# Will this change to a Trainium2 kernel pass its check?

The kernel runs 3 model parts in a row (gptneo, yuan, nllbd) on the 8 cores of one Trainium2 chip. It is written with Tile and Bass and kept as a source tree under src/, which a build step joins into one file. The check builds it, runs it in the instruction-level simulator with the race detector on, and compares the outputs with a reference. The source before the change passes.

## The change

~~~diff
--- a/src/common/arena.py
+++ b/src/common/arena.py
@@ -91,7 +91,7 @@
 }
 SBUF = REGIONS | GPTNEO | YUAN | NLLBD | KEPT
 PSUM = {
-    "vec_p": (0, (96,), BF),
+    "vec_p": (7, (96,), BF),
     "cs_p": (7, (128,), F32),
     **{f"t{i}": (i, (4, 128), BF) for i in range(4)},
     **{f"g_dn{i}": (i, (2, 256), F32) for i in range(4)},
--- a/src/common/vectors.py
+++ b/src/common/vectors.py
@@ -28,6 +28,7 @@
     pe, dve, mem, sem = core.nc.tensor, core.nc.vector, core.mem, core.sem
     at = first(WIDTHS, "yuan_cos")
     pe.wait_ge(sem["brow"], 16 * len(WIDTHS))
+    pe.wait_ge(sem["vec"], 3)
     pe.matmul(mem["cs_p"], mem["ones"][0:1, :], mem["brow"][0:1, at : at + 128], start=True, stop=True).then_inc(sem["vec"], 1)
     dve.wait_ge(sem["vec"], 4)
     dve.tensor_copy(mem["cs"].rearrange("p a b -> p (a b)"), mem["cs_p"]).then_inc(sem["vec"], 1)
--- a/src/gptneo/norm.py
+++ b/src/gptneo/norm.py
@@ -1,4 +1,4 @@
-from src.common import flip
+from src.common import flip, vectors
 from src.common.norm import row_stats
 from src.common.types import ALU
 from src.common.vectors import ROWS, first
@@ -10,8 +10,9 @@
     row_stats(core, mem["g_x"], 2048, 1e-5, small[:, 0:24], small[:, 24:26], small[:, 26:28], "g_norm", 0)
     dve.wait_ge(sem["g_norm"], 4)
     dve.tensor_scalar(xn, mem["g_x"], small[:, 24:25], small[:, 27:28], ALU.subtract, ALU.mult).then_inc(sem["g_xn"], 1)
+    vectors.turn(core)
     pe.wait_ge(sem["g_xn"], 1)
-    for eng in (pe, act, dve):
+    for eng in (act, dve):
         eng.wait_ge(sem["vec"], 3)
     gain, bias = (mem["vec"][:, first(ROWS, n) :][:, 0:16] for n in ("gptneo_g_m", "gptneo_b_m"))
     flip.blocks(core, xn, mem["g_hT"], gain, bias, "g_tp", "g_hTa", "g_hTv")
--- a/src/main.py
+++ b/src/main.py
@@ -15,12 +15,10 @@
     nc = tc.nc
     core = Core(tc, ins, schedule.SEMS)
     mem = core.mem
-    with tc.tile_critical(name="front"):
-        schedule.front(core)
     with exchange.opened(core, schedule.SLOTS) as cc:
         core.open(cc, schedule.SLOTS)
-        with tc.tile_critical(name="rest"):
-            schedule.rest(core)
+        with tc.tile_critical(name="stack"):
+            schedule.run(core)
     nc.sync.dma_start(outs[0][:, :], mem["y0"].rearrange("p r f -> p (r f)"))
     for c in range(2):
         half = outs[1][:, 1024 * c : 1024 * c + 1024].rearrange("p (r f) -> p r f", r=8)
--- a/src/nllbd/plan.py
+++ b/src/nllbd/plan.py
@@ -1,19 +1,21 @@
+from src.common.exchange import ARRIVED
 SEMS = ["n_rows", "n_rowe", "n_mem", "n_meme", "n_pay", "n_payt", "n_paye", "n_payc", "n_stat", "n_u", "n_post"]
 SEMS += ["n_flip", "n_flipe", "n_sc", "n_max", "n_exp", "n_prob", "n_pt", "n_pte", "n_mix", "n_mixe", "n_x", "n_xc", "n_xs"]
 SEMS += ["n_ht", "n_hid", "n_dn", "n_dna", "n_dnv", "n_y2", "n_y2e"]
 SITES = ("a", "c", "m")
 SLOTS = [f"n_pay_{s}" for s in SITES] + ["n_mix_a", "n_mix_c", "n_parts", "n_y2_all"]
-W_QKV, W_O, W_CK, W_CV, MEM, W_CQ, W_CO, W_UP, W_DOWN = 29, 32, 33, 34, 35, 36, 37, 38, 39
+W_QKV, W_O, W_CQ, MEM, W_CK, W_CV, W_CO, W_UP, W_DOWN = 29, 32, 33, 34, 35, 36, 37, 38, 39
 WIDTH = {"a": 384, "c": 128, "m": 512}
 COL = {"a": 0, "c": 384, "m": 512}
 BIAS = {"a": "nllbd_b_q", "c": "nllbd_b_cq", "m": "nllbd_b_up"}
 def stream(core):
     mem, ins = core.mem, core.ins
     by_row = lambda n: ins["nllbd_" + n][:, :].rearrange("(r p) n -> p r n", p=128)
-    done = [("y_proj", 2)]
-    loads = [(mem["n_w_qkv"][:, :, 128 * i : 128 * i + 128], by_row("w_" + n), done) for i, n in enumerate("qkv")]
-    loads += [(mem["n_w_" + n], by_row("w_" + n), done) for n in ("o", "ck", "cv")]
-    loads += [(mem["n_mem"], ins["nllbd_mem"][:, :].rearrange("(c p) d -> p c d", p=128), [("y_sc", 32)])]
-    loads += [(mem["n_w_" + n], by_row("w_" + n), done) for n in ("cq", "co")]
-    return loads + [(mem["n_w_" + n], by_row("w_" + n), [("y_sc", 32)]) for n in ("up", "down")]
+    after = lambda slot: [(slot, ARRIVED)]
+    loads = [(mem["n_w_qkv"][:, :, 128 * i : 128 * i + 128], by_row("w_" + n), after("y_mix1")) for i, n in enumerate("qkv")]
+    loads += [(mem["n_w_" + n], by_row("w_" + n), after("n_pay_a")) for n in ("o", "cq")]
+    loads += [(mem["n_mem"], ins["nllbd_mem"][:, :].rearrange("(c p) d -> p c d", p=128), after("n_pay_a"))]
+    loads += [(mem["n_w_" + n], by_row("w_" + n), after("n_pay_a")) for n in ("ck", "cv")]
+    loads += [(mem["n_w_" + n], by_row("w_" + n), after("n_pay_c")) for n in ("co", "up")]
+    return loads + [(mem["n_w_down"], by_row("w_down"), after("n_pay_m"))]
 
--- a/src/schedule.py
+++ b/src/schedule.py
@@ -8,17 +8,15 @@
 from src.yuan import plan as yuan
 SEMS = consts.NAMES + stream.RING_NAMES + vectors.NAMES + gptneo.SEMS + yuan.SEMS + nllbd.SEMS
 SLOTS = exchange.SLOTS + gptneo.SLOTS + yuan.SLOTS + nllbd.SLOTS
-def front(core):
+def run(core):
     gptneo.load_input(core)
     vectors.load(core)
-    stream.issue(core, gptneo.stream(core)[: gptneo.DOWN], 0)
+    loads = gptneo.stream(core)
+    stream.issue(core, loads, 0)
+    stream.issue(core, loads + yuan.stream(core, core.nc.sync.partition_id()) + nllbd.stream(core), len(loads))
     consts.build(core)
-    vectors.turn(core)
+    pid = core.nc.gpsimd.partition_id()
     norm.run(core)
-def rest(core):
-    pid = core.nc.gpsimd.partition_id()
-    loads = gptneo.stream(core) + yuan.stream(core, core.nc.sync.partition_id()) + nllbd.stream(core)
-    stream.issue(core, loads, gptneo.DOWN)
     gptneo.own_input(core, pid)
     vectors.own_gains(core, pid)
     consts.build_late(core)
--- a/src/yuan/plan.py
+++ b/src/yuan/plan.py
@@ -1,4 +1,5 @@
 import concourse.bass as bass
+from src.common.exchange import ARRIVED
 SEMS = ["y_kt", "y_kta", "y_ktv", "y_norm", "y_tp", "y_hTa", "y_hTv", "y_proj", "y_rot", "y_qkv", "y_q", "y_qe", "y_sn", "y_sc"]
 SEMS += ["y_qx", "y_soft", "y_exp", "y_pn", "y_mx", "y_mix", "y_out", "y_y1", "y_res"]
 SLOTS = ["y_mix0", "y_mix1", "y_y1_all"]
@@ -19,5 +20,6 @@
     for c in range(2):
         cols = ins["yuan_w_o"][:, bass.ds(pid * 128 + 1024 * c, 128)].rearrange("(k p) n -> p k n", p=128)
         w_o.append((mem["y_w_o"][:, :, c, :], cols, [("y_proj", 2)]))
+    w[0][2].append(("g_y0_all", ARRIVED))
     return k[:2] + w + k[2:] + v[:4] + w_o + v[4:]
 
~~~

## Review

The diff moves the PSUM tile vec_p from bank 0 to bank 7, where cs_p is declared, and moves vectors.turn into norm.run. Starting from the hunk in src/common/arena.py: which SBUF regions overlap?

~~~text
$ cat -n src/common/arena.py | sed -n '1,80p'
1	from src.common.types import BF, F32
2	KB = 1024
3	R1, R2, R3, R4, R5, R6, R7, R8 = (k * KB for k in (0, 32, 64, 88, 120, 152, 160, 162))
4	TOP = 204 * KB
5	REGIONS = {
6	    "g_w_up": (R1, (16, 1024), BF),
7	    "g_w_down": (R2, (8, 2048), BF),
8	    "y_k0": (R4, (32, 512), BF),
9	    "y_w_qkv": (R3, (16, 3, 256), BF),
10	    "y_k1": (R1, (32, 512), BF),
11	    "y_v0": (R2, (32, 512), BF),
12	    "y_v1": (R5, (32, 512), BF),
13	    "y_w_o": (R3, (16, 2, 128), BF),
14	    "n_w_qkv": (R3 + 8 * KB, (8, 384), BF),
15	    **{f"n_w_{n}": (R3 + k * KB, (8, 128), BF) for n, k in (("o", 14), ("ck", 16), ("cv", 18), ("cq", 20), ("co", 22))},
16	    "n_w_up": (R4, (8, 512), BF),
17	    "n_w_down": (R4 + 8 * KB, (4, 1024), BF),
18	    "n_mem": (R4 + 16 * KB, (3, 1024), BF),
19	    "n_memT": (R4 + 22 * KB, (8, 3, 128), BF),
20	    "y_qx": (R6, (32, 128), BF),
21	    "y_px": (R7, (32, 4, 4), BF),
22	}
23	GPTNEO = {
24	    "g_x": (R8, (2048,), BF),
25	    "g_xn": (R8 + 4 * KB, (2048,), BF),
26	    "g_hT": (R8 + 8 * KB, (16, 128), BF),
27	    "g_hidT": (R8 + 12 * KB, (8, 128), BF),
28	    "g_part": (R8 + 14 * KB, (8, 256), BF),
29	    "g_got": (R8 + 18 * KB, (8, 256), BF),
30	}
31	YUAN = {
32	    "y_y0T": (R8, (16, 128), BF),
33	    "y_t1": (R8 + 4 * KB, (4, 2, 64), F32),
34	    "y_t2": (R8 + 6 * KB, (4, 2, 64), F32),
35	    "y_qkv": (R8 + 8 * KB, (6, 128), BF),
36	    "y_qm": (R8 + 9 * KB + 512, (2, 128), BF),
37	    "y_km": (R8 + 10 * KB, (2, 128), BF),
38	    "y_vT": (R8 + 10 * KB + 512, (2, 128), BF),
39	    "y_diag": (R8 + 11 * KB, (128,), BF),
40	    "y_pv": (R8 + 11 * KB + 512, (128,), F32),
41	    "y_s": (R8 + 12 * KB, (132,), F32),
42	    "y_p": (R8 + 12 * KB + 544, (132,), F32),
43	    "y_pb": (R8 + 13 * KB + 128, (128,), BF),
44	    "y_pt": (R8 + 13 * KB + 384, (4, 32), BF),
45	    "y_sq": (R8 + 14 * KB, (2048,), BF),
46	    "y_mix": (R8 + 18 * KB, (2, 8, 2, 64), BF),
47	}
48	NLLBD = {
49	    "n_rows": (R1, (2, 1024), F32),
50	    "n_z": (R1 + 8 * KB, (512,), F32),
51	    "n_out": (R1 + 10 * KB, (512,), BF),
52	    "n_got": (R1 + 11 * KB, (8, 140), BF),
53	    "n_mixes": (R1 + 14 * KB, (8, 128), BF),
54	    "n_p": (R1 + 16 * KB, (2, 384), F32),
55	    "n_pb": (R1 + 19 * KB, (2, 384), BF),
56	    "n_pT": (R1 + 21 * KB, (2, 3, 128), BF),
57	    "n_part": (R1 + 23 * KB, (8, 128), BF),
58	    "n_parts": (R1 + 25 * KB, (8, 128), BF),
59	    "y2": (R1 + 27 * KB, (8, 128), BF),
60	    "n_hidT": (R1 + 29 * KB, (4, 128), BF),
61	    "n_x": (R1 + 30 * KB, (128,), F32),
62	    "n_x_bf": (R1 + 30 * KB + 512, (128,), BF),
63	    "n_x_lo": (R1 + 30 * KB + 768, (128,), BF),
64	    "n_y2_own": (R1 + 31 * KB, (128,), BF),
65	    "n_qT": (R1 + 31 * KB + 256, (128,), BF),
66	    "n_kT": (R1 + 31 * KB + 512, (128,), BF),
67	    "n_mix_own": (R1 + 31 * KB + 768, (128,), BF),
68	    "n_pay": (R4 + 28 * KB, (140,), BF),
69	    "n_ckT": (R4 + 29 * KB, (384,), BF),
70	    "n_cv": (R4 + 30 * KB, (3, 128), BF),
71	}
72	KEPT = {
73	    "y0": (R8 + 22 * KB, (8, 256), BF),
74	    "y1": (R8 + 26 * KB, (8, 256), BF),
75	    "brow": (R8 + 30 * KB, (3072,), BF),
76	    "y0_own": (R8 + 36 * KB, (256,), BF),
77	    "y_mix_own": (R8 + 36 * KB + 512, (2, 2, 64), BF),
78	    "y1_own": (R8 + 37 * KB, (256,), BF),
79	    "y0_res": (R8 + 37 * KB + 512, (2, 128), BF),
80	    "x_own": (R8 + 38 * KB, (256,), BF),
~~~

Lines 1 to 80 gave the SBUF regions: n_w_up, n_w_down and n_mem lie in R4 with y_k0, n_w_qkv lies in R3 with y_w_qkv and y_w_o. They did not show the PSUM banks. Reading on in the same file: which tiles lie in banks 0 and 7?

~~~text
$ cat -n src/common/arena.py | sed -n '81,150p'
81	    "vrow": (R8 + 38 * KB + 512, (128,), BF),
82	    "mask": (R8 + 38 * KB + 768, (128,), BF),
83	    "ident": (R8 + 39 * KB, (128,), BF),
84	    "ones": (R8 + 39 * KB + 256, (128,), BF),
85	    "cs": (R8 + 39 * KB + 512, (2, 64), BF),
86	    "vec": (R8 + 40 * KB, (96,), F32),
87	    "vec_bf": (R8 + 40 * KB + 384, (96,), BF),
88	    "small": (R8 + 40 * KB + 576, (40,), F32),
89	    "half": (R8 + 40 * KB + 736, (1,), F32),
90	    "gown": (R8 + 40 * KB + 768, (3,), F32),
91	}
92	SBUF = REGIONS | GPTNEO | YUAN | NLLBD | KEPT
93	PSUM = {
94	    "vec_p": (0, (96,), BF),
95	    "cs_p": (7, (128,), F32),
96	    **{f"t{i}": (i, (4, 128), BF) for i in range(4)},
97	    **{f"g_dn{i}": (i, (2, 256), F32) for i in range(4)},
98	    **{f"g_up{i}": (4 + i, (4, 128), F32) for i in range(2)},
99	    "g_y0": (6, (256,), F32),
100	    **{f"y_kt{i}": ((4, 5, 7)[i], (2, 512), BF) for i in range(3)},
101	    "y_qk": (6, (4, 2, 64), F32),
102	    "y_v": (0, (256,), F32),
103	    "y_tp": (1, (6, 128), BF),
104	    "y_sn": (1, (2, 128), F32),
105	    "y_pn": (1, (128,), F32),
106	    **{f"y_sc{i}": (2 + i, (4, 4, 32), F32) for i in range(2)},
107	    **{f"y_mx{i}": ((0, 6)[i], (128,), F32) for i in range(2)},
108	    "y_y1": (2, (256,), F32),
109	    "n_u": (0, (512,), F32),
110	    "n_mx": (0, (128,), F32),
111	    "n_payp": (1, (128,), BF),
112	    "n_tp": (1, (2, 128), BF),
113	    "n_htp": (1, (4, 128), BF),
114	    **{f"n_sc{h}": (2 + h, (384,), F32) for h in range(2)},
115	    **{f"n_dn{h}": (2 + h, (512,), F32) for h in range(2)},
116	    **{f"n_pt{h}": (4 + h, (3, 128), BF) for h in range(2)},
117	    "n_rowp": (6, (512,), F32),
118	    "n_memp": (6, (8, 128), BF),
119	    "n_memk": (6, (384,), F32),
120	    "n_memv": (6, (3, 128), F32),
121	    "n_y": (7, (128,), F32),
122	}
~~~

After the change bank 7 holds vec_p, cs_p, y_kt2 and n_y by the diff and lines 95, 100 and 121; bank 0 holds t0 by line 96. One memory hazard is cs_p over a vec_p still being read. Following the hunk in src/common/vectors.py: who writes and reads both tiles, and who increments and waits on vec?

~~~text
$ cat -n src/common/vectors.py | sed -n '1,60p'
1	import concourse.bass as bass
2	NAMES = ["vrow", "brow", "vec", "gown"]
3	ROWS = {"gptneo_g_m": 16, "gptneo_b_m": 16, "yuan_g_a": 16}
4	ROWS |= {f"nllbd_{v}_{s}": 8 for s in "acm" for v in "gb"}
5	WIDTHS = {"gptneo_b_up": 1024, "gptneo_b_down": 256, "yuan_cos": 64, "yuan_sin": 64}
6	WIDTHS |= {f"nllbd_b_{n}": 512 if n == "up" else 128 for n in ("q", "k", "v", "cq", "up", "o", "co", "down", "ck", "cv")}
7	def first(table, name):
8	    names = list(table)
9	    return sum(table[n] for n in names[: names.index(name)])
10	def load(core):
11	    act, mem, ins, sem = core.nc.scalar, core.mem, core.ins, core.sem
12	    for n, rows in ROWS.items():
13	        at = first(ROWS, n)
14	        act.dma_start(mem["vrow"][at : at + rows, :], ins[n][:].rearrange("(r p) -> r p", p=128)).then_inc(sem["vrow"], 16)
15	    for n, width in WIDTHS.items():
16	        at = first(WIDTHS, n)
17	        src = ins[n][:, :] if n.startswith("yuan") else ins[n][:].unsqueeze(0)
18	        act.dma_start(mem["brow"][0:1, at : at + width], src).then_inc(sem["brow"], 16)
19	def turn(core):
20	    pe, dve, mem, sem = core.nc.tensor, core.nc.vector, core.mem, core.sem
21	    pe.wait_ge(sem["const"], 3)
22	    pe.wait_ge(sem["vrow"], 16 * len(ROWS))
23	    pe.transpose(mem["vec_p"], mem["vrow"][0:96, :], mem["ident"][0:96, 0:96]).then_inc(sem["vec"], 1)
24	    dve.wait_ge(sem["vec"], 1)
25	    dve.tensor_copy(mem["vec"], mem["vec_p"]).then_inc(sem["vec"], 1)
26	    dve.tensor_copy(mem["vec_bf"], mem["vec_p"]).then_inc(sem["vec"], 1)
27	def spread_turns(core):
28	    pe, dve, mem, sem = core.nc.tensor, core.nc.vector, core.mem, core.sem
29	    at = first(WIDTHS, "yuan_cos")
30	    pe.wait_ge(sem["brow"], 16 * len(WIDTHS))
31	    pe.matmul(mem["cs_p"], mem["ones"][0:1, :], mem["brow"][0:1, at : at + 128], start=True, stop=True).then_inc(sem["vec"], 1)
32	    dve.wait_ge(sem["vec"], 4)
33	    dve.tensor_copy(mem["cs"].rearrange("p a b -> p (a b)"), mem["cs_p"]).then_inc(sem["vec"], 1)
34	def own_gains(core, pid):
35	    pool, mem, sem = core.nc.gpsimd, core.mem, core.sem
36	    pool.wait_ge(sem["vec"], 3)
37	    for i, s in enumerate("acm"):
38	        x = pool.tensor_copy(mem["gown"][:, i : i + 1], mem["vec"][:, bass.ds(pid + first(ROWS, f"nllbd_g_{s}"), 1)])
39	    x.then_inc(sem["gown"], 1)
~~~

Lines 23 to 33 order the vec_p copies before cs_p through vec at 3, with the wait added on the tensor engine. The diff also drops that wait from norm.run before flip.blocks, called there. In src/common/flip.py: which banks and vectors does it touch, on which engines?

~~~text
$ cat -n src/common/flip.py | sed -n '1,45p'
1	from src.common.types import ACT, ALU
2	def blocks(core, x, out, gain, bias, tp, by_act, by_dve):
3	    pe, act, dve, mem, sem = core.nc.tensor, core.nc.scalar, core.nc.vector, core.mem, core.sem
4	    for q in range(4):
5	        bank = mem[f"t{q}"]
6	        for j in range(4):
7	            k = 4 * q + j
8	            i = pe.transpose(bank[:, j, :], x[:, 128 * k : 128 * k + 128], mem["ident"])
9	        i.then_inc(sem[tp], 1)
10	        if q % 2 == 0:
11	            act.wait_ge(sem[tp], q + 1)
12	        else:
13	            dve.wait_ge(sem[tp], q + 1)
14	        for j in range(4):
15	            k = 4 * q + j
16	            scale = gain[:, k : k + 1]
17	            if q % 2 == 0 and bias is not None:
18	                i = act.activation(out[:, k, :], bank[:, j, :], ACT.Identity, bias=bias[:, k : k + 1], scale=scale)
19	            elif q % 2 == 0:
20	                i = act.activation(out[:, k, :], bank[:, j, :], ACT.Copy, scale=scale)
21	            elif bias is not None:
22	                i = dve.tensor_scalar(out[:, k, :], bank[:, j, :], scale, bias[:, k : k + 1], ALU.mult, ALU.add)
23	            else:
24	                i = dve.tensor_scalar(out[:, k, :], bank[:, j, :], scale, None, ALU.mult)
25	        i.then_inc(sem[by_act if q % 2 == 0 else by_dve], 1)
~~~

The diff showed vec at 3 now guarding cs_p. The diff merges front and rest in src/schedule.py into one run and issues all loads before the norm. In that file: what stands in the order after vectors.own_gains, and when does spread_turns come?

~~~text
$ cat -n src/schedule.py | sed -n '1,50p'
1	from src.common import consts, exchange, stream, vectors
2	from src.gptneo import down, norm, reduce, up
3	from src.gptneo import plan as gptneo
4	from src.nllbd import attend, ffn, prepare, residual, sources
5	from src.nllbd import norm as norms
6	from src.nllbd import plan as nllbd
7	from src.yuan import keys, output, project, rotary, scores, softmax, values
8	from src.yuan import plan as yuan
9	SEMS = consts.NAMES + stream.RING_NAMES + vectors.NAMES + gptneo.SEMS + yuan.SEMS + nllbd.SEMS
10	SLOTS = exchange.SLOTS + gptneo.SLOTS + yuan.SLOTS + nllbd.SLOTS
11	def front(core):
12	    gptneo.load_input(core)
13	    vectors.load(core)
14	    stream.issue(core, gptneo.stream(core)[: gptneo.DOWN], 0)
15	    consts.build(core)
16	    vectors.turn(core)
17	    norm.run(core)
18	def rest(core):
19	    pid = core.nc.gpsimd.partition_id()
20	    loads = gptneo.stream(core) + yuan.stream(core, core.nc.sync.partition_id()) + nllbd.stream(core)
21	    stream.issue(core, loads, gptneo.DOWN)
22	    gptneo.own_input(core, pid)
23	    vectors.own_gains(core, pid)
24	    consts.build_late(core)
25	    up.run(core)
26	    vectors.spread_turns(core)
27	    down.run(core)
28	    reduce.send_parts(core)
29	    keys.transpose(core, range(0, 8))
30	    reduce.run(core)
31	    output.residual(core, pid)
32	    keys.transpose(core, range(8, 12))
33	    project.run(core)
34	    rotary.turn(core)
35	    keys.transpose(core, range(12, 16))
36	    rotary.flip(core)
37	    rotary.expand(core, 0)
38	    scores.new(core)
39	    for n in range(16, 32):
40	        scores.cached(core, 0, [2 * n - 32, 2 * n - 31])
41	        keys.transpose(core, [n])
42	    rotary.expand(core, 1)
43	    softmax.run(core, 0)
44	    scores.cached(core, 1, range(32))
45	    values.run(core, 0, range(4))
46	    values.send(core, 0)
47	    softmax.run(core, 1)
48	    values.run(core, 1, range(3))
49	    output.part(core, 0)
50	    values.run(core, 1, [3])
~~~

Flip lines 5 to 24 use t0 to t3, in banks 0 to 3 by arena.py line 96, and put vector reads on the scalar and vector engines, which keep their wait. Schedule line 26 puts spread_turns after up.run. Open now: the new load order and waits. From stream.issue and ARRIVED in the diff: where are they used?

~~~text
$ grep -rnE 'ARRIVED|stream\.|RING|def issue|def ring|"brow"|"const"|core\.open|tile_critical|DOWN\b|W_(QKV|O|CK|CV|CQ|CO|UP|DOWN)|\bMEM\b' src
src/main.py:18:    with tc.tile_critical(name="front"):
src/main.py:21:        core.open(cc, schedule.SLOTS)
src/main.py:22:        with tc.tile_critical(name="rest"):
src/gptneo/down.py:1:from src.common.stream import RING, RING_NAMES
src/gptneo/down.py:2:from src.gptneo.plan import DOWN
src/gptneo/down.py:11:        pe.wait_ge(sem[RING_NAMES[(DOWN + c) % RING]], 16 * ((DOWN + c) // RING + 1))
src/gptneo/reduce.py:2:from src.common.exchange import ARRIVED, gather, scatter
src/gptneo/reduce.py:15:    pe.matmul(acc, mem["ones"][0:1, :], mem["brow"][0:1, at : at + 256], start=False, stop=False)
src/gptneo/reduce.py:16:    pe.wait_ge(sem["g_parts"], ARRIVED)
src/gptneo/plan.py:4:UP, DOWN = 0, 4
src/gptneo/up.py:1:from src.common.stream import RING, RING_NAMES
src/gptneo/up.py:9:    pe.wait_ge(sem["brow"], 16 * len(WIDTHS))
src/gptneo/up.py:12:        pe.matmul(mem[f"g_up{m // 4}"][:, m % 4, :], mem["brow"][0:1, at + 128 * m : at + 128 * m + 128], mem["ones"][0:1, :], start=m % 4 == 0, stop=False, skip_group_check=True)
src/gptneo/up.py:15:        pe.wait_ge(sem[RING_NAMES[(UP + c) % RING]], 16 * ((UP + c) // RING + 1))
src/nllbd/norm.py:1:from src.common.exchange import ARRIVED, gather
src/nllbd/norm.py:28:    dve.wait_ge(sem[f"n_pay_{site}"], ARRIVED)
src/nllbd/norm.py:34:    pe.wait_ge(sem[f"n_pay_{site}"], ARRIVED)
src/nllbd/sources.py:1:from src.common.stream import RING, RING_NAMES
src/nllbd/sources.py:3:from src.nllbd.plan import MEM, W_CK, W_CV
src/nllbd/sources.py:7:        pe.wait_ge(sem[RING_NAMES[MEM % RING]], 16 * (MEM // RING + 1))
src/nllbd/sources.py:17:    pe.wait_ge(sem[RING_NAMES[W_CK % RING]], 16 * (W_CK // RING + 1))
src/nllbd/sources.py:23:    pe.matmul(mem["n_memk"], mem["brow"][0:1, at : at + 128], mem["ones"][0:1, 0:1].to_broadcast([1, 384]), start=False, stop=True).then_inc(sem["n_mem"], 1)
src/nllbd/sources.py:28:    pe.wait_ge(sem[RING_NAMES[W_CV % RING]], 16 * (W_CV // RING + 1))
src/nllbd/sources.py:34:        x = pe.matmul(mem["n_memv"][:, c, :], mem["ones"][0:1, :], mem["brow"][0:1, at : at + 128], start=False, stop=True, skip_group_check=True)
src/nllbd/plan.py:6:W_QKV, W_O, W_CK, W_CV, MEM, W_CQ, W_CO, W_UP, W_DOWN = 29, 32, 33, 34, 35, 36, 37, 38, 39
src/nllbd/ffn.py:1:from src.common.exchange import ARRIVED, gather, scatter
src/nllbd/ffn.py:2:from src.common.stream import RING, RING_NAMES
src/nllbd/ffn.py:5:from src.nllbd.plan import W_DOWN
src/nllbd/ffn.py:15:    pe.wait_ge(sem[RING_NAMES[W_DOWN % RING]], 16 * (W_DOWN // RING + 1))
src/nllbd/ffn.py:34:    pe.matmul(acc, mem["ones"][0:1, :], mem["brow"][0:1, at : at + 128], start=True, stop=False)
src/nllbd/ffn.py:38:    pe.wait_ge(sem["n_parts"], ARRIVED)
src/nllbd/ffn.py:46:    dve.wait_ge(sem["n_y2_all"], ARRIVED)
src/nllbd/ffn.py:47:    dve.wait_ge(sem["y_y1_all"], ARRIVED)
src/nllbd/prepare.py:1:from src.common.stream import RING, RING_NAMES
src/nllbd/prepare.py:3:from src.nllbd.plan import BIAS, COL, SITES, W_CQ, W_QKV, W_UP, WIDTH
src/nllbd/prepare.py:4:LOADS = ((W_QKV, W_QKV + 1, W_QKV + 2), (W_CQ,), (W_UP,))
src/nllbd/prepare.py:12:            pe.wait_ge(sem[RING_NAMES[load % RING]], 16 * (load // RING + 1))
src/nllbd/prepare.py:22:        x = pe.matmul(ps, mem["ones"][0:1, :], mem["brow"][0:1, b : b + WIDTH[site]], start=False, stop=True)
src/nllbd/residual.py:1:from src.common.exchange import ARRIVED
src/nllbd/residual.py:2:from src.common.stream import RING, RING_NAMES
(82 lines in all)
~~~

The grep was cut at 40 of 82 lines; it showed ring waits in sources.py lines 7, 17, 28, prepare.py line 12 and ffn.py line 15, but no ARRIVED definition. One deadlock hazard is a load held for an exchange behind its consumer. What order do these stages have in src/schedule.py after line 50?

~~~text
$ cat -n src/schedule.py | sed -n '48,90p'
48	    values.run(core, 1, range(3))
49	    output.part(core, 0)
50	    values.run(core, 1, [3])
51	    values.send(core, 1)
52	    prepare.row(core, 0, 0)
53	    output.part(core, 1)
54	    output.finish(core)
55	    decode(core)
56	def decode(core):
57	    mem = core.mem
58	    norms.send(core, 0, mem["y1_own"][:, 0:128], mem["y1_own"][:, 0:128])
59	    prepare.row(core, 0, 1)
60	    norms.project(core, 0)
61	    output.spread(core)
62	    attend.queries(core, 0)
63	    attend.run(core, 0)
64	    for c in range(3):
65	        sources.flip(core, c)
66	    residual.add(core, 0)
67	    norms.send(core, 1, mem["n_x"], mem["n_x_bf"])
68	    residual.keep(core, 0)
69	    prepare.row(core, 1, 0)
70	    prepare.row(core, 1, 1)
71	    sources.keys(core)
72	    norms.project(core, 1)
73	    sources.values(core)
74	    attend.queries(core, 1)
75	    attend.run(core, 1)
76	    prepare.row(core, 2, 0)
77	    residual.add(core, 1)
78	    norms.send(core, 2, mem["n_x"], mem["n_x_bf"])
79	    residual.keep(core, 1)
80	    prepare.row(core, 2, 1)
81	    norms.project(core, 2)
82	    ffn.run(core)
83	    ffn.reduce(core)
~~~

The earlier grep left the ring rule and the definition of ARRIVED unshown, and the diff passes loads to stream.issue with waits on it. Which engine issues each load in src/common/stream.py, what waits precede it, and how are the ring semaphores counted?

~~~text
$ grep -rnE . src/common/stream.py
1:RING = 8
2:RING_NAMES = [f"ring{i}" for i in range(RING)]
3:def issue(core, loads, start):
4:    sync = core.nc.sync
5:    for i, (dst, src, credits) in enumerate(loads[start:], start):
6:        if i >= RING:
7:            sync.wait_ge(core.sem[RING_NAMES[i % RING]], 16 * (i // RING))
8:        for name, value in credits:
9:            sync.wait_ge(core.sem[name], value)
10:        sync.dma_start(dst, src).then_inc(core.sem[RING_NAMES[i % RING]], 16)
~~~

The diff adds waits on exchange slots at ARRIVED, imported from src/common/exchange.py, for the load queue. What count is ARRIVED there?

~~~text
$ cat -n src/common/exchange.py | sed -n '1,75p'
1	SLOTS = ["sent"]
2	ARRIVED = 16
3	LANDING = ["g_got", "y0", "y_mix", "y1", "n_got", "n_mixes", "n_parts", "y2"]
4	def opened(core, slots):
5	    return core.tc.collective(replica_groups=[list(range(8))], sems=len(slots), shared_outs=[core.mem[n] for n in LANDING])
6	def gather(core, out, own, arrived, sent, pattern):
7	    core.cc.remote_dma_broadcast_einops(out, own, remote_sem=core.slot[arrived], local_sem=core.slot[sent], repeat=pattern)
8	def scatter(core, out, parts, arrived, sent, pattern, sizes):
9	    core.cc.remote_dma_broadcast_einops(out, parts, remote_sem=core.slot[arrived], local_sem=core.slot[sent], rearrange=pattern, sizes=sizes)
~~~

Stream lines 5 to 10 put all loads on the one sync queue in list order, and ARRIVED is 16; which count a slot reaches was not shown. The diff adds a wait on g_y0_all to w[0], ahead of k[2:], while schedule line 29 runs keys.transpose for 0 to 7 before reduce.run. In src/yuan/plan.py: how many key blocks are in k[:2], and under what credits?

~~~text
$ cat -n src/yuan/plan.py | sed -n '1,40p'
1	import concourse.bass as bass
2	SEMS = ["y_kt", "y_kta", "y_ktv", "y_norm", "y_tp", "y_hTa", "y_hTv", "y_proj", "y_rot", "y_qkv", "y_q", "y_qe", "y_sn", "y_sc"]
3	SEMS += ["y_qx", "y_soft", "y_exp", "y_pn", "y_mx", "y_mix", "y_out", "y_y1", "y_res"]
4	SLOTS = ["y_mix0", "y_mix1", "y_y1_all"]
5	K0, W_QKV, K0B, K1, V0, W_O, V1 = 8, 10, 13, 15, 19, 23, 25
6	BANKS = 32
7	def cache(core, which, chunk):
8	    src = core.ins[f"yuan_{which}_past"][:, :, :, :].rearrange("(n l) h (s j) e -> (l h s) n (j e)", l=2, j=4)
9	    dst = core.mem[f"y_{which}{chunk // 4}"]
10	    return dst[:, 8 * (chunk % 4) : 8 * (chunk % 4) + 8, :], src[:, 8 * chunk : 8 * chunk + 8, :]
11	def stream(core, pid):
12	    mem, ins = core.mem, core.ins
13	    w = [(mem["y_w_qkv"][:, :, i, :], ins[f"yuan_w_{n}"][:, :].rearrange("(k p) n -> p k n", p=128), []) for i, n in enumerate("qkv")]
14	    k = [(*cache(core, "k", c), []) for c in range(8)]
15	    k[4][2].append(("g_up", 2))
16	    v = [(*cache(core, "v", c), []) for c in range(8)]
17	    v[0][2].append(("g_dn", 4))
18	    w_o = []
19	    for c in range(2):
20	        cols = ins["yuan_w_o"][:, bass.ds(pid * 128 + 1024 * c, 128)].rearrange("(k p) n -> p k n", p=128)
21	        w_o.append((mem["y_w_o"][:, :, c, :], cols, [("y_proj", 2)]))
22	    return k[:2] + w + k[2:] + v[:4] + w_o + v[4:]
~~~

Lines 8 to 22 give chunks of 8 blocks each; k[:2] holds blocks 0 to 15, and the loads from w[0] on would wait for g_y0_all. Which blocks transpose 0 to 7 needs was not shown. Also open: whether merging front and rest lost an order for constants. Who increments const, and how do slots become semaphores?

~~~text
$ grep -rnE '\bK0B?\b|\bK1\b|"const"|"late"|"x_own"|self\.(slot|sem)|def (open|transpose|build|build_late|own_input|load_input)\b|nc\.sync|sync\.wait|"y_k[01]?"|y_k\{|"g_(x|in|load)"|"(ones|mask|half)"\]?[,)]|memset|g_y0_all' src
src/main.py:24:    nc.sync.dma_start(outs[0][:, :], mem["y0"].rearrange("p r f -> p (r f)"))
src/main.py:27:        nc.sync.dma_start(half, mem["y1"][:, :, 128 * c : 128 * c + 128])
src/main.py:28:    nc.sync.dma_start(outs[2][:, :], mem["y2"].rearrange("p r f -> p (r f)"))
src/gptneo/norm.py:9:    dve.wait_ge(sem["g_in"], 16)
src/gptneo/norm.py:10:    row_stats(core, mem["g_x"], 2048, 1e-5, small[:, 0:24], small[:, 24:26], small[:, 26:28], "g_norm", 0)
src/gptneo/norm.py:12:    dve.tensor_scalar(xn, mem["g_x"], small[:, 24:25], small[:, 27:28], ALU.subtract, ALU.mult).then_inc(sem["g_xn"], 1)
src/gptneo/reduce.py:14:    pe.matmul(acc, mem["ident"], mem["x_own"], start=True, stop=False)
src/gptneo/reduce.py:23:    gather(core, y0, y0_own, "g_y0_all", "sent", "R p f -> S p R f")
src/gptneo/plan.py:2:SEMS = ["g_in", "g_own", "g_norm", "g_xn", "g_tp", "g_hTa", "g_hTv", "g_up", "g_hid", "g_dn", "g_pa", "g_pv", "g_y0p", "g_y0"]
src/gptneo/plan.py:3:SLOTS = ["g_parts", "g_y0_all"]
src/gptneo/plan.py:11:def load_input(core):
src/gptneo/plan.py:12:    core.nc.sync.dma_start(core.mem["g_x"], core.ins["gptneo_x"][:, :]).then_inc(core.sem["g_in"], 16)
src/gptneo/plan.py:13:def own_input(core, pid):
src/gptneo/plan.py:15:    pool.wait_ge(sem["g_in"], 16)
src/gptneo/plan.py:16:    pool.tensor_copy(mem["x_own"], mem["g_x"][:, bass.ds(pid * 256, 256)]).then_inc(sem["g_own"], 1)
src/nllbd/norm.py:33:    pool.tensor_tensor(small[:, 19:20], small[:, 18:19], mem["half"], ALU.pow).then_inc(sem["n_stat"], 1)
src/nllbd/attend.py:26:        pe.wait_ge(sem["mask"], 2)
src/nllbd/attend.py:30:            pe.matmul(mem[f"n_sc{h}"][:, :n], mem["ident"], mem["mask"], start=True, stop=False)
src/schedule.py:20:    loads = gptneo.stream(core) + yuan.stream(core, core.nc.sync.partition_id()) + nllbd.stream(core)
src/common/norm.py:13:    pool.tensor_tensor(rstd[:, 1:2], rstd[:, 0:1], core.mem["half"], ALU.pow).then_inc(s, 1)
src/common/arena.py:8:    "y_k0": (R4, (32, 512), BF),
src/common/arena.py:10:    "y_k1": (R1, (32, 512), BF),
src/common/arena.py:24:    "g_x": (R8, (2048,), BF),
src/common/arena.py:80:    "x_own": (R8 + 38 * KB, (256,), BF),
src/common/core.py:6:        self.sem = {n: tc.alloc_semaphore(n) for n in names}
src/common/core.py:7:    def open(self, cc, slots):
src/common/core.py:8:        self.cc, self.slot = cc, dict(zip(slots, cc.sems))
src/common/core.py:9:        self.sem |= {n: c.sem for n, c in self.slot.items()}
src/common/stream.py:4:    sync = core.nc.sync
src/common/stream.py:7:            sync.wait_ge(core.sem[RING_NAMES[i % RING]], 16 * (i // RING))
src/common/stream.py:9:            sync.wait_ge(core.sem[name], value)
src/common/consts.py:2:NAMES = ["const", "mask", "zeros"]
src/common/consts.py:3:def build(core):
src/common/consts.py:4:    pool, mem, sem = core.nc.gpsimd, core.mem, core.sem["const"]
src/common/consts.py:6:    pool.memset(mem["half"], -0.5).then_inc(sem, 1)
src/common/consts.py:7:    pool.memset(mem["ones"], 1.0)
src/common/consts.py:8:    pool.memset(ident, 0.0).then_inc(sem, 1)
src/common/consts.py:11:def build_late(core):
src/common/consts.py:13:    pool.memset(mem["y_px"], 0.0)
src/common/consts.py:14:    pool.memset(mem["y_qx"], 0.0).then_inc(sem["zeros"], 1)
(56 lines in all)
~~~

The grep showed core.py line 9 adding slots to sem, so the new sync waits resolve, g_y0_all gathered in reduce.py line 23, and consts.py lines 6 and 8 increasing const on gpsimd; a third increment was not shown. It did not show the key index. In src/yuan/keys.py: which load must each transpose see, and what does it wait for?

~~~text
$ cat -n src/yuan/keys.py | sed -n '1,45p'
1	from src.common.stream import RING, RING_NAMES
2	from src.yuan.plan import K0, K0B, K1
3	def emptied_by_dve(n):
4	    return 2 * (n // 3) + (1 if n % 3 == 0 else 2)
5	def load_of(chunk):
6	    return K0 + chunk if chunk < 2 else K0B + chunk - 2
7	def transpose(core, banks):
8	    nc, mem, sem = core.nc, core.mem, core.sem
9	    pe, act, dve = nc.tensor, nc.scalar, nc.vector
10	    for n in banks:
11	        if n % 4 == 0:
12	            i = load_of(n // 4)
13	            pe.wait_ge(sem[RING_NAMES[i % RING]], 16 * (i // RING + 1))
14	        if n >= 3:
15	            if n % 3 == 1:
16	                pe.wait_ge(sem["y_kta"], n // 3)
17	            else:
18	                pe.wait_ge(sem["y_ktv"], emptied_by_dve(n - 3))
19	        elif n == 2:
20	            pe.wait_ge(sem["vec"], 5)
21	        ps = mem[f"y_kt{n % 3}"]
22	        for g in (2 * n, 2 * n + 1):
23	            for j in range(4):
24	                at = slice(128 * j, 128 * j + 128)
25	                i = pe.transpose(ps[:, g % 2, at], mem[f"y_k{g // 32}"][:, g % 32, at], mem["ident"])
26	        i.then_inc(sem["y_kt"], 1)
27	        out = mem[f"y_k{n // 16}"][:, 2 * n % 32 : 2 * n % 32 + 2, :]
28	        eng = act if n % 3 == 1 else dve
29	        eng.wait_ge(sem["y_kt"], n + 1)
30	        if n % 3 == 1:
31	            act.copy(out, ps).then_inc(sem["y_kta"], 1)
32	        else:
33	            dve.tensor_copy(out, ps).then_inc(sem["y_ktv"], 1)
~~~

keys.py lines 11 to 13 show that transposes 0 to 7 need chunks 0 and 1, which are k[:2], and chunk 2 is first needed by transpose 8. The bank 7 order and the wait on g_y0_all have been weighed. What does the check show for the changed kernel as a whole?

## Verdict

1. vec_p moves to bank 7, shared with cs_p, y_kt2 and n_y (arena.py 94, 95, 100, 121). Both copies of vec_p raise vec to 3 (vectors.py 23-26); the new tensor wait at 3 precedes cs_p. y_kt2 waits for vec at 5 (keys.py 19-20). Closed up to that point; n_y was not read.
2. The tensor engine loses its vec wait before flip.blocks, but t0 in bank 0 no longer meets vec_p. The scalar and vector engines read gain and bias (flip.py 16-24) and keep the wait. The vec increment of cs_p follows 3, so it cannot stand in for a copy.
3. w[0] waits for g_y0_all. Transposes 0 to 7 need chunks 0 and 1 (keys.py 5-13), which are k[:2], ahead of it; transpose 8 follows reduce.run (schedule.py 29-32). No cycle there.
4. n_w_qkv waits for y_mix1, sent at line 51 before prepare.row at line 52. Loads 32 to 36, 37 to 38 and 39 follow the sends at lines 58, 67 and 78, ahead of their stages. The renumbered indices match the list.
5. R4 loads over y_k0 formerly waited for y_sc at 32. Now n_pay_a, n_pay_c or n_pay_m likely implies the scores are done; the sender's waits and collective ordering in the detector were not read. This weighs most and stays open.
6. The merged critical section and the rest of the constants were read in part. The likely result is a pass.

Forecast: passes.

## The check

~~~text
tile_stack_gptneo_yuan_nllbd.py: 32 modules, 1037 lines
Relative error of output 0 in the simulator: 2.730e-03
Relative error of output 1 in the simulator: 3.998e-03
Relative error of output 2 in the simulator: 6.298e-03
1 passed
~~~

## What the pass rests on

The check passed, with relative errors of 2.730e-03, 3.998e-03 and 6.298e-03. Arena.py lines 94 and 96 and flip.py lines 5 to 8 show that bank 7 separates vec_p from t0, while the tensor engine no longer waits for vec before the flip. Does the kernel fail once vec_p is back in bank 0, and by which message?

The move of vec_p to bank 7 lets the changed norm.run drop the tensor engine's wait for vec at 3. With vec_p back in bank 0 it shares bytes with t0. The tensor engine then waits for g_xn at 1 before the first transpose of flip.blocks, while the vector engine, which raised g_xn just before, still has both copies of vec_p to make. Nothing orders those reads before the write to t0, so the race detector should report a conflict on bank 0, or the second copy should read bytes of t0.

~~~diff
--- a/src/common/arena.py
+++ b/src/common/arena.py
@@ -91,7 +91,7 @@
 }
 SBUF = REGIONS | GPTNEO | YUAN | NLLBD | KEPT
 PSUM = {
-    "vec_p": (7, (96,), BF),
+    "vec_p": (0, (96,), BF),
     "cs_p": (7, (128,), F32),
     **{f"t{i}": (i, (4, 128), BF) for i in range(4)},
     **{f"g_dn{i}": (i, (2, 256), F32) for i in range(4)},
~~~

The check should fail with a data race in PSUM bank 0 between the tensor engine's write of t0 and a vector engine copy of vec_p; a bad read of vec_p is the less likely form.

~~~text
tile_stack_gptneo_yuan_nllbd.py: 32 modules, 1037 lines
E   concourse.bass_interp.WorkerRaceCondition: Worker process crashed during simulation: 1 (exit code 1), 2 (exit code 1), 3 (exit code 1), 4 (exit code 1), 5 (exit code 1), 6 (exit code 1), 7 (exit code 1), 8 (exit code 1)
E   Worker 1 raised bass_rust.PsumBankConflict: PSUM bank conflict (core 0): DVE READ(bank0) and the earlier PE WRITE(bank0) both use PSUM bank 0, partitions 0-31, and nothing orders them: the earlier instruction is PE instruction #2 and engine DVE is only synchronized with PE instructions through #1. Two engines may not access one 2048-byte PSUM bank within the same 32-partition quadrant at the same time, reads included and whether or not their bytes overlap (here partitions 0-127 on PE and 0-127 on DVE): the bank is one single-ported RAM per partition and the hardware does not arbitrate. On trn2 the NEFF runs to completion and NRT reports TRAINIUM_NC_ERROR_TYPE_PSUM_COLLISION (NRT_EXEC_COMPLETED_WITH_ERR, code 1004), a colliding read can return corrupted data and a colliding Activation or DVE write is mostly dropped; measured for every pairing of a PE write, an Activation read or write and a DVE read or write in one block, clean across quadrants and across banks. Order the two with a semaphore wait, or put them on different banks. (neuron-cc's scheduler fences such pairs, in a pass
E   Prior Instruction I-280 :  PE Matmult wait:S[g_xn]>=1 out=[dt.bfloat16@bank0_set:[[1024, 128], [1, 128]]] in=[dt.bfloat16@timed_kernel/ident_241_set:[[128, 128], [1, 128]], dt.bfloat16@timed_kernel/g_xn_254_set:[[2048, 128], [1, 128]]] start_tensor_calc=True stop_tensor_calc=True is_transpose=True tile_size=(128, 128) tile_position=(0, 0)  layer=timed_kernel
E   Current Instruction I-273 : DVE TensorCopy wait:S[vec]>=1 out=[dt.float32@timed_kernel/vec_272_set:[[96, 128], [1, 96]]] in=[dt.bfloat16@bank0_set:[[1024, 128], [1, 96]]]  update:S[vec]++1 layer=timed_kernel
E   Prior WRITE AP: PhysicalAccessPattern(ap=[[1024, 128], [1, 128]], offset=0, dtype=dt.bfloat16, dynamic_ap_info=None, memref='bank0', memsetref='bank0_set', shape_register=None, bass_ap=None)
E   Current READ AP: PhysicalAccessPattern(ap=[[1024, 128], [1, 96]], offset=0, dtype=dt.bfloat16, dynamic_ap_info=None, memref='bank0', memsetref='bank0_set', shape_register=None, bass_ap=None)
E   Prior Instruction Traceback:
E     File "test_sim_stack_gptneo_yuan_nllbd.py", line 1161, in test_tile_stack_gptneo_yuan_nllbd
E       _rtest()
E     File "test_sim_stack_gptneo_yuan_nllbd.py", line 867, in test_tile_stack_gptneo_yuan_nllbd
E       _ret = tile_stack_gptneo_yuan_nllbd_kernel(tc, ins, outs)
E     File "src/main.py:21, in tile_stack_gptneo_yuan_nllbd_kernel
E       schedule__run(core)
E     File "src/schedule.py:19, in schedule__run
E       gptneo_norm__run(core)
E     File "src/gptneo/norm.py:18, in gptneo_norm__run
E       common_flip__blocks(core, xn, mem["g_hT"], gain, bias, "g_tp", "g_hTa", "g_hTv")
E     File "src/common/flip.py:8, in common_flip__blocks
E       i = pe.transpose(bank[:, j, :], x[:, 128 * k : 128 * k + 128], mem["ident"])
E   Current Instruction Traceback:
E     File "test_sim_stack_gptneo_yuan_nllbd.py", line 1161, in test_tile_stack_gptneo_yuan_nllbd
E       _rtest()
E     File "test_sim_stack_gptneo_yuan_nllbd.py", line 867, in test_tile_stack_gptneo_yuan_nllbd
E       _ret = tile_stack_gptneo_yuan_nllbd_kernel(tc, ins, outs)
E     File "src/main.py:21, in tile_stack_gptneo_yuan_nllbd_kernel
E       schedule__run(core)
E     File "src/schedule.py:19, in schedule__run
E       gptneo_norm__run(core)
E     File "src/gptneo/norm.py:13, in gptneo_norm__run
E       common_vectors__turn(core)
E     File "src/common/vectors.py:25, in common_vectors__turn
E       dve.tensor_copy(mem["vec"], mem["vec_p"]).then_inc(sem["vec"], 1)
E   (The other workers' errors are in this exception's `raised`, and on stderr.)
1 failed
~~~

## Why

In src/gptneo/norm.py the change issues both vector copies of vec_p after the instruction that raises g_xn and drops the tensor engine's wait for vec at 3, so its wait for g_xn does not cover those copies. src/common/arena.py puts vec_p in bank 7, away from t0. With only vec_p put back in bank 0, the check failed: PsumBankConflict named the first copy and a transpose of flip.blocks, with nothing ordering them. The runs do not isolate the dropped wait from the moved turn. The kernel held with a shared bank, the copies issued before g_xn and the tensor wait on vec; with the copies after g_xn and no such wait, it held in separate banks and failed in a shared one.

Read before the verdict: src/common/arena.py:1-80, src/common/arena.py:81-150, src/common/vectors.py:1-60, src/common/flip.py:1-45, src/schedule.py:1-50, src/schedule.py:48-90, src/common/exchange.py:1-75, src/yuan/plan.py:1-40, src/yuan/keys.py:1-45.
